# Will this change to a Trainium2 kernel pass its check?

The kernel runs 3 model parts in a row (pythia410, gru, glmedge) on the 8 cores of one Trainium2 chip. It is written with Tile and Bass and kept as a source tree under src/, which a build step joins into one file. The check builds it, runs it in the instruction-level simulator with the race detector on, and compares the outputs with a reference. The source before the change passes.

## The change

~~~diff
--- a/src/schedule.py
+++ b/src/schedule.py
@@ -126,10 +126,10 @@
     e_loads.out_weights(e, S, w.ei, p.xT_done[4])
     yield 0.0
 ORDER = (
-    "PLPLNLFOPP TFFFTFFFFF FNFFFFFFBL BBBBBBBBBF OBFFFFFFBB BBBFBBFBBF FBFBBBBFBB LBFBBKTFBM BCBBBBFBBB FOFGGGBGGF "
-    "FTCKFFCFFF FGFBFRFBBB GBFBBBBGBB GBBBFGBFRB FBBRGBLBLG BBFRBFBFKF CGKRFRLRFC LFFCFFBFFR FFGBBGRBBB BGBFGBLBBB "
-    "BFFGBRBGFF BLFBBLBBBR BRRBFEBLFE GGEERKFCRF FCEEFRRFGG EEGEFKFFFG FBGBBBRRRB EBREBBGBBR BG",
-    "BERRREBBBE EBBBBRBBBR BBBBBEBERC CERR",
+    "NLPFPLPLOP NTFFTFFFFF FFLFFFFFFB BBBBBBBFBB OBLFFFOFFB FFFBBBBBBB BBFFFBBBFB KBBBTBLFBF CBFFFBBBFB BBBBMFGFBG "
+    "KGGGCTFFFF FCFFFKBGBR BGFBBBFBGG LBBBBBGRBB GBFRFFBBFB BRBFGBBLBF FBKRLCGFFR RFCFFFBFGF BBRFGBGBLB RBBGBFFBBG "
+    "BFBBLGRBLF FFBBBBBRFB RBFBRBEGGR FECECFREFF EEFFERFFGE RFBGGFGGBC BRBRRBKBRB BBKGBREEGB E",
+    "RBRRBBEBBE BBBBRBBLBR BBBBEBEREC EECRR",
 )
 def parts(w):
     chains = dict(P=prepares(w), N=norm(w.L, w.p, w.k, w.ring, w.X, 1), F=fronts(w), B=backs(w), C=close(w), T=late_sends(w), O=others(w), G=gru_steps(w), R=gru_rows(w),
~~~

## Review

The change alters the ORDER strings in src/schedule.py, which set the interleaving of named generator chains. Which files make up src/, and how large is the tree that these chains come from?

~~~text
$ wc -l src/*
    1 src/NAME
  206 src/build.py
   23 src/common/arena.py
   32 src/common/banks.py
   14 src/common/consts.py
   24 src/common/exchange.py
    6 src/common/fold.py
   21 src/common/lanes.py
    8 src/common/names.py
   25 src/common/norms.py
    7 src/common/pe.py
   29 src/common/point.py
   12 src/common/sections.py
   18 src/common/stream.py
   26 src/common/vectors.py
    7 src/common/weave.py
   72 src/glmedge/attend.py
    7 src/glmedge/config.py
   19 src/glmedge/loads.py
   28 src/glmedge/output.py
   23 src/glmedge/plan.py
   40 src/glmedge/prepare.py
   50 src/glmedge/project.py
    7 src/gru/config.py
   15 src/gru/loads.py
   79 src/gru/mlp.py
   18 src/gru/plan.py
   33 src/gru/prepare.py
   40 src/gru/steps.py
   79 src/main.py
   87 src/pythia410/attend.py
   12 src/pythia410/config.py
   22 src/pythia410/down.py
   46 src/pythia410/ln.py
   22 src/pythia410/loads.py
   28 src/pythia410/plan.py
   51 src/pythia410/prepare.py
   32 src/pythia410/qkv.py
   12 src/pythia410/rope.py
   34 src/pythia410/total.py
   34 src/pythia410/up.py
  141 src/schedule.py
 1490 total
~~~

The change touches the ORDER tuple near line 128 of src/schedule.py. What does the code around it do with each letter, and how are the two strings consumed?

~~~text
$ cat -n src/schedule.py | sed -n '90,169p'
90	        yield from e_prepare.keys(w.L, w.e, w.k, w.ring, q)
91	def glm(w):
92	    L, e, k, ring = w.L, w.e, w.k, w.ring
93	    yield from e_project.rms(L, e, w.v, k, ring, w.pid, w.g.yg_in)
94	    yield from e_project.project(L, e, ring)
95	    yield from e_project.rotate(L, e, k, ring)
96	    yield from e_attend.scores(L, e, k, ring)
97	    yield from e_attend.soft(L, e, k, ring)
98	    yield from e_attend.mix(L, e, ring, w.X)
99	    yield from output(L, e, k, ring, w.X, w.S, w.pid, w.y2d)
100	def later_loads(w):
101	    S, p, g, e = w.S, w.p, w.g, w.e
102	    S.lane.wait(p.xs_in[0])
103	    S.longest = 512
104	    loads.up_weights(p, S, w.pi)
105	    S.lane.wait(p.land_in[0])
106	    yield 0.0
107	    loads.down_weights(p, S, w.pi)
108	    yield 0.0
109	    g_loads.recurrent(g, S, w.gi, w.pid)
110	    yield 0.0
111	    loads.columns(p, S, w.pi, w.pid)
112	    for q in range(2):
113	        e_loads.keys(e, S, w.ei, q)
114	    yield 0.0
115	    g_loads.mlp(g, S, w.gi)
116	    yield 0.0
117	    for q in range(2, 6):
118	        e_loads.keys(e, S, w.ei, q)
119	        yield 0.0
120	    e_loads.kv_weights(e, S, w.ei)
121	    yield 0.0
122	    e_loads.values(e, S, w.ei)
123	    yield 0.0
124	    e_loads.q_weights(e, S, w.ei, p.xT_in[4], p.xT_done[3])
125	    yield 0.0
126	    e_loads.out_weights(e, S, w.ei, p.xT_done[4])
127	    yield 0.0
128	ORDER = (
129	    "PLPLNLFOPP TFFFTFFFFF FNFFFFFFBL BBBBBBBBBF OBFFFFFFBB BBBFBBFBBF FBFBBBBFBB LBFBBKTFBM BCBBBBFBBB FOFGGGBGGF "
130	    "FTCKFFCFFF FGFBFRFBBB GBFBBBBGBB GBBBFGBFRB FBBRGBLBLG BBFRBFBFKF CGKRFRLRFC LFFCFFBFFR FFGBBGRBBB BGBFGBLBBB "
131	    "BFFGBRBGFF BLFBBLBBBR BRRBFEBLFE GGEERKFCRF FCEEFRRFGG EEGEFKFFFG FBGBBBRRRB EBREBBGBBR BG",
132	    "BERRREBBBE EBBBBRBBBR BBBBBEBERC CERR",
133	)
134	def parts(w):
135	    chains = dict(P=prepares(w), N=norm(w.L, w.p, w.k, w.ring, w.X, 1), F=fronts(w), B=backs(w), C=close(w), T=late_sends(w), O=others(w), G=gru_steps(w), R=gru_rows(w),
136	                  M=g_prepare.mlp(w.L, w.g, w.v, w.ring), K=glm_keys(w), E=glm(w), L=later_loads(w))
137	    begin(w)
138	    play(chains, ORDER[0])
139	    yield *w.y0d[0:4], *w.y1d[0:2]
140	    play(chains, ORDER[1])
141	    yield w.y0d[4], *w.y1d[2:5], w.y2d
~~~

The 42-file list gives the tree, and the later loads L wait on a lane and on signals such as p.xT_in[4] and p.xT_done[3]. What are chains P, F, B, C, T, O and G in lines 1-80 of src/schedule.py?

~~~text
$ cat -n src/schedule.py | sed -n '1,80p'
1	from src.common.weave import play, run
2	from src.glmedge import attend as e_attend
3	from src.glmedge import loads as e_loads
4	from src.glmedge import prepare as e_prepare
5	from src.glmedge import project as e_project
6	from src.glmedge.output import output
7	from src.gru import loads as g_loads
8	from src.gru import mlp as g_mlp
9	from src.gru import prepare as g_prepare
10	from src.gru import steps
11	from src.gru.config import GROUPS
12	from src.pythia410 import attend, loads, prepare
13	from src.pythia410.down import down
14	from src.pythia410.ln import norm, send, spread, warm
15	from src.pythia410.qkv import qkv
16	from src.pythia410.total import total
17	from src.pythia410.up import up
18	def begin(w):
19	    L, S, Q, k, p, ring = w.L, w.S, w.Q, w.k, w.p, w.ring
20	    loads.tokens(p, S, w.pi, w.pid, 0)
21	    loads.tokens(p, S, w.pi, w.pid, 1)
22	    loads.qkv_weights(p, S, w.pi)
23	    loads.vectors(p, Q, w.pi)
24	    loads.small(p, Q, w.pi)
25	    warm(L, k, ring)
26	    run(norm(L, p, k, ring, w.X, 0))
27	    send(p, w.X, 0)
28	def prepares(w):
29	    L, k, p, ring = w.L, w.k, w.p, w.ring
30	    prepare.qkv(L, p, k, ring)
31	    yield 0.0
32	    prepare.angles(L, p, k, ring)
33	    yield 0.0
34	    prepare.up(L, p, ring)
35	    yield 0.0
36	    prepare.constants(L, p, k)
37	    yield 0.0
38	def others(w):
39	    L, k, v, g, e = w.L, w.k, w.v, w.g, w.e
40	    e_prepare.tables(L, e)
41	    g_loads.vectors(v, w.S, w.gi, w.pid)
42	    e_loads.vectors(v, w.S, w.ei)
43	    e_loads.angles(e, w.S, w.ei)
44	    yield 0.0
45	    v.turn(L, w.ring.take(L.pe), k.ident, k.ready)
46	    yield from g_prepare.state(L, g, v, k, w.ring)
47	    yield from e_prepare.rotation(L, e, k)
48	def fronts(w):
49	    L, p, k, ring = w.L, w.p, w.k, w.ring
50	    yield from spread(L, p, 0)
51	    for c in range(5):
52	        yield from qkv(L, p, k, ring, c)
53	        if c < 4:
54	            yield from spread(L, p, c + 1)
55	        yield from up(L, p, ring, c)
56	        for t in (2 * c, 2 * c + 1):
57	            yield from attend.peaks(L, p, k, ring, t)
58	def backs(w):
59	    L, p, k, ring = w.L, w.p, w.k, w.ring
60	    for c in range(5):
61	        for f in (attend.shift, attend.weights, attend.mix):
62	            for t in (2 * c, 2 * c + 1):
63	                yield from f(L, p, k, ring, t)
64	        yield from attend.turn_mix(L, p, k, ring, c)
65	        yield from down(L, p, ring, w.X, c)
66	def late_sends(w):
67	    for c in range(1, 5):
68	        send(w.p, w.X, c, w.p.recv_in[c - 3] if c > 2 else w.p.land_in[0])
69	        yield 0.0
70	def close(w):
71	    for c in range(5):
72	        yield from total(w.L, w.p, w.k, w.ring, w.X, w.S, c, w.y0d)
73	def gru_steps(w):
74	    for c in range(4):
75	        yield from steps.drive(w.L, w.g, w.k, w.p.xg, w.p.xg_in, c)
76	        for s in (2 * c, 2 * c + 1):
77	            yield from steps.step(w.L, w.g, w.X, s)
78	def gru_rows(w):
79	    L, g, ring = w.L, w.g, w.ring
80	    for n, (s0, s1) in enumerate(GROUPS):
~~~

F holds spread, qkv, up and peaks; B holds shift, weights, mix, turn_mix, down; L runs later_loads. Chains such as F and B share w.L, and the file list names src/common/lanes.py. What do Lane.mark and Lane.wait do, which decides whether a mark can be waited on before it exists?

~~~text
$ grep -rnE . src/common/lanes.py
1:class Lane:
2:    def __init__(self, tc, eng, name):
3:        self.eng, self.sem, self.n, self.seen, self.last = eng, tc.alloc_semaphore(f"lane_{name}"), 0, {}, -1
4:    def mark(self, ins):
5:        at = int(ins.ins.name.split("-")[1])
6:        if at <= self.last:
7:            raise ValueError(f"{ins.ins.name} is marked behind I-{self.last}")
8:        self.last = at
9:        ins.then_inc(self.sem, 1)
10:        self.n += 1
11:        return self.sem, self.n
12:    def wait(self, *marks):
13:        for sem, n in filter(None, marks):
14:            if self.seen.get(sem.num, 0) < n:
15:                self.eng.wait_ge(sem, n)
16:                self.seen[sem.num] = n
17:class Lanes:
18:    def __init__(self, tc, name=""):
19:        nc = tc.nc
20:        for k, eng in (("pe", nc.tensor), ("act", nc.scalar), ("dve", nc.vector), ("pool", nc.gpsimd), ("sp", nc.sync)):
21:            setattr(self, k, Lane(tc, eng, name + k))
~~~

src/schedule.py calls play(chains, ORDER[n]) imported from src/common/weave.py. What does play do with the letters, and what happens to a chain that is exhausted or not finished?

~~~text
$ grep -rnE . src/common/weave.py
1:def run(*stages):
2:    for s in stages:
3:        for _ in s:
4:            pass
5:def play(chains, order):
6:    for letter in order.replace(" ", ""):
7:        next(chains[letter], None)
~~~

play takes one next per letter, and a mark that is still None is not waited on, because Lane.wait drops None. The letter totals of both versions agree, but the thirteenth L moves behind the first section's yield. Where does src/pythia410/plan.py place its tiles, and which marks start as None?

~~~text
$ cat -n src/pythia410/plan.py | sed -n '1,28p'
1	from types import SimpleNamespace
2	from src.common.names import BF16, CORES, F32, P
3	from src.pythia410.config import CH, CHUNKS, D, KT, NT, T
4	def front():
5	    return [("land", (P, 3, CORES, KT, 32), BF16, (0, 3)), ("xT1", (P, KT, CH), BF16, (0, 3)), ("xT0", (P, KT, CH), BF16), ("wqkv", (P, KT, 384), BF16), ("wup", (P, KT, 512), BF16), ("xb", (P, 2, 2, CH), BF16), ("sq", (P, 2, 2, CH), BF16), ("tn", (P, 2, 2, CH), BF16)]
6	def back():
7	    return [("bqkv", (P, 6, 64), F32), ("brow", (1, 3, P), BF16), ("bup", (P, 4), F32), ("bout", (P, 1), F32),
8	            ("vecb", (P, 38), BF16), ("vec", (P, 38), F32), ("cs", (P, 2, 8, NT), BF16), ("st", (P, 2, 2, 6), F32), ("mv", (P, 2, 2), F32), ("rs", (P, 2), F32), 
9	            ("fr", (P, 2, 4, 16), F32), ("m4", (P, 2, 4, 4, 8), F32), ("qb", (P, 2, 4, 64), BF16),
10	            ("wdn", (P, 4, D), BF16), ("wo", (P, D), BF16), ("qk", (66, 4, T), BF16), ("va", (P, NT, 2, 65), BF16),
11	            ("mx", (P, 2, 2, 4), F32), ("nm", (P, 2, 2), BF16), ("xs", (P, CHUNKS, KT, 32), BF16, (0, 4)), ("pT", (P, 4, NT, P), BF16, (1, 5)), ("rc", (P, 2, 2), F32),
12	            ("mix", (P, 2, 2, 64), BF16), ("mixT", (P, 2, CH), BF16), ("hid", (P, 2, 4, CH), BF16),
13	            ("part", (P, CORES, CH), BF16, (1, 5)), ("recv", (P, CORES, CH), BF16),
14	            ("xc", (P, NT, P), BF16), ("y0T", (P, CH), BF16), ("odd", (P, 4, P), BF16), ("rowsT", (P, 2, P), BF16),
15	            ("xg", (P, CORES, 512), BF16)]
16	def place(arena, at):
17	    f, mid = arena.table("p", front(), at, (0, 4))
18	    b, end = arena.table("p", back(), mid, (0, 5))
19	    b["csr"] = arena.place("p_csr", (NT, 2, 1024), BF16, at=arena.at("p_part"), life=(0, 0))
20	    for n, name in enumerate(("xin", "xh")):
21	        b[name] = arena.place("p_" + name, (P, 2, D), BF16, at=arena.at("p_pT") + 4096 * n, life=(0, 0))
22	    m = SimpleNamespace(**f, **b)
23	    m.xT = [m.xT0, m.xT1]
24	    m.xh_done, m.x_in, m.xs_in, m.land_in, m.xT_in, m.xT_done = {}, {}, {}, {}, {}, {}
25	    m.qb_free, m.qk_in, m.v_in, m.nm_in, m.nm_free, m.pT_in, m.pT_free = [None] * 2, {}, {}, {}, [None] * 2, {}, [None] * 4
26	    m.mix_free, m.mixT_in, m.mixT_free, m.xb_free, m.hid_in, m.hid_free = [None] * 2, {}, [None] * 2, [None] * 2, {}, [None] * 2
27	    m.part_in, m.part_sent, m.mix_in, m.recv_in, m.y_read, m.rows_sent, m.xg_in = {}, None, {}, {}, None, (), {}
28	    return m, mid, end
~~~

In the new string the second N comes before the first T, where in the old one it came after the second T. What do norm, send and spread of src/pythia410/ln.py write, and which marks do they set and wait for?

~~~text
$ cat -n src/pythia410/ln.py | sed -n '1,46p'
1	from src.common.names import ALU, BF16, P
2	from src.common.pe import turn
3	from src.pythia410.config import EPS, KT, D
4	def norm(L, m, k, ring, X, j):
5	    pe, act, dve = L.pe, L.act, L.dve
6	    e, n = dve.eng, (P, 32)[j]
7	    x = m.xin[0:n, j, :]
8	    dve.wait(*m.x_in[j])
9	    e.bn_stats(m.st[0:n, j, 0, :], x[:, 0:512])
10	    a = dve.mark(e.bn_stats(m.st[0:n, j, 1, :], x[:, 512:1024]))
11	    dve.wait(a)
12	    a = dve.mark(e.bn_aggr(m.mv[0:n, j, :], m.st[0:n, j].rearrange("p a s -> p (a s)")))
13	    dve.wait(a)
14	    a = dve.mark(e.tensor_scalar(m.rs[0:n, j:j + 1], m.mv[0:n, j, 1:2], EPS, None, op0=ALU.add))
15	    dve.wait(a)
16	    a = dve.mark(e.reciprocal(m.rs[0:n, j:j + 1], m.rs[0:n, j:j + 1]))
17	    act.wait(a)
18	    a = act.mark(act.eng.sqrt(m.rs[0:n, j:j + 1], m.rs[0:n, j:j + 1]))
19	    dve.wait(a)
20	    a = dve.mark(e.tensor_scalar(m.xh[0:n, j, :], x, m.mv[0:n, j, 0:1], m.rs[0:n, j:j + 1], op0=ALU.subtract, op1=ALU.mult))
21	    yield 0.0
22	    bank = ring.take(pe)
23	    pe.wait(a, k.ready)
24	    tx = bank.bf16(BF16, KT, n)
25	    for i in range(KT):
26	        ins = turn(pe, tx[:, i, :], m.xh[0:n, j, i:D:KT], k.ident)
27	    m.xh_done[j] = b = pe.mark(ins)
28	    act.wait(b)
29	    for i, c in enumerate(range(4) if j == 0 else (4,)):
30	        m.xs_in[c] = act.mark(act.eng.copy(m.xs[:, c], tx[:, :, 32 * i:32 * i + 32]))
31	    bank.free = (m.xs_in[c],)
32	    yield 0.3
33	def warm(L, k, ring):
34	    bank = ring.take(L.pe)
35	    L.pe.wait(k.ready)
36	    for _ in range(16):
37	        ins = L.pe.eng.matmul(bank.f32(4, P), k.ident[:], k.ones[:].unsqueeze(1).to_broadcast([P, 4, P]), start=True, stop=True)
38	    bank.free = (L.pe.mark(ins),)
39	def send(m, X, c, *after):
40	    m.land_in[c], _ = X.xhat.gather(m.land[:, c % 3], m.xs[:, c], "R p k t -> S p R k t", m.xs_in[c], *after)
41	def spread(L, m, c):
42	    dve = L.dve
43	    dve.wait(m.land_in[c], m.xT_done.get(c - 2))
44	    dst = m.xT[c % 2][:].rearrange("p k (r t) -> p r k t", t=32)
45	    m.xT_in[c] = dve.mark(dve.eng.tensor_copy(dst, m.land[:, c % 3]))
46	    yield 0.0
~~~

xs_in[4] comes from the second step of norm, and csr lies on part, xin and xh on pT. What guards part and recv, which exist once each, in src/pythia410/down.py?

~~~text
$ cat -n src/pythia410/down.py | sed -n '1,22p'
1	from src.common.names import CORES, P
2	from src.common.pe import chain
3	from src.pythia410.config import CH
4	def down(L, m, ring, X, c):
5	    pe, act, r = L.pe, L.act, c % 2
6	    for dd in range(CORES // 2):
7	        bank = ring.take(pe)
8	        s = bank.f32(2, CH)
9	        pe.wait(m.mixT_in[c], m.hid_in[c], *m.wdn_in)
10	        for a in range(2):
11	            cols = slice((2 * dd + a) * P, (2 * dd + a + 1) * P)
12	            ins = chain(pe, s[:, a, :], [(m.wo[:, cols], m.mixT[:, r, :])] + [(m.wdn[:, i, cols], m.hid[:, r, i, :]) for i in range(4)])
13	            if a == 0:
14	                yield 0.62
15	        b = pe.mark(ins)
16	        act.wait(b, m.part_sent, m.cs_in)
17	        m.part_in[c] = act.mark(act.eng.copy(m.part[:, 2 * dd:2 * dd + 2, :], s))
18	        bank.free = (m.part_in[c],)
19	        yield 0.62
20	    m.mixT_free[r] = m.hid_free[r] = b
21	    m.recv_in[c], m.part_sent = X.part.swap(m.recv[:], m.part[:], "R p S t -> S p R t", m.part_in[c], m.xg_in.get(c - 1))
22	    yield 0.0
~~~

The single recv tile is named in src/pythia410/plan.py line 13. When does total of src/pythia410/total.py read recv, and which marks does it set?

~~~text
$ cat -n src/pythia410/total.py | sed -n '1,34p'
1	from src.common.names import ACT, ALU, BF16, CORES, P
2	from src.common.pe import turn
3	from src.pythia410.config import CH
4	def total(L, m, k, ring, X, S, c, y0d):
5	    pe, act, dve = L.pe, L.act, L.dve
6	    bank = ring.take(pe)
7	    s = bank.f32(CH)
8	    pe.wait(m.xc_in, m.recv_in[c])
9	    for j in range(2):
10	        pe.eng.matmul(s[:, j * P:(j + 1) * P], m.xc[:, 2 * c + j, :], k.ident[:], start=(j == 0), stop=False)
11	    for i in range(CORES):
12	        ins = pe.eng.matmul(s, k.ident[:], m.recv[:, i, :], start=False, stop=(i == CORES - 1))
13	    a = pe.mark(ins)
14	    if c < 4:
15	        dve.wait(a)
16	        o = dve.mark(dve.eng.tensor_scalar(m.odd[:, c, :], s[:, 1:CH:2], m.bout[:], None, op0=ALU.add))
17	        m.xg_in[c], m.odd_sent = X.odd.gather(m.xg[:, :, c * P:(c + 1) * P], m.odd[:, c, :], "R p t -> S p R t", o)
18	        act.wait(o)
19	    act.wait(a, m.y_read)
20	    y = act.mark(act.eng.activation(m.y0T[:], s, ACT.Identity, bias=m.bout[:]))
21	    bank.free = (y,)
22	    yield 1.1
23	    bank = ring.take(pe)
24	    pe.wait(y)
25	    out = bank.bf16(BF16, 2, P)
26	    for j in range(2):
27	        ins = turn(pe, out[:, j, :], m.y0T[:, j * P:(j + 1) * P], k.ident)
28	    m.y_read = b = pe.mark(ins)
29	    act.wait(b, *m.rows_sent)
30	    r = act.mark(act.eng.copy(m.rowsT[:], out))
31	    bank.free = (r,)
32	    dst = y0d[c].rearrange("(j p) (r c) -> p j r c", p=P, c=P)
33	    m.rows_sent = S.store(dst[:, :, 0, :], m.rowsT[:], r), X.first.send("y0", lambda rank: dst[:, :, rank, :], m.rowsT[:], r)
34	    yield 0.13
~~~

The plan starts nm_free, pT_free, mix_free and mixT_free with None, so a missing mark is a skipped wait. Which guards do peaks, shift, weights and mix in src/pythia410/attend.py set and wait for, relative to xin and xh under pT?

~~~text
$ cat -n src/pythia410/attend.py | sed -n '1,80p'
1	from src.common.names import ACT, ALU, AX, BF16, P
2	from src.common.pe import turn
3	from src.pythia410.config import SCALE
4	def peaks(L, m, k, ring, t):
5	    pe, dve, j, ts = L.pe, L.dve, t % 2, slice(t * P, (t + 1) * P)
6	    nk = (t + 1) * P
7	    n_c = -(-nk // 512)
8	    for h in range(2):
9	        for c in range(n_c):
10	            n = min(512, nk - c * 512)
11	            bank = ring.take(pe)
12	            s = bank.f32(n)
13	            pe.wait(m.qk_in[t])
14	            ins = pe.eng.matmul(s, m.qk[0:64, h, ts], m.qk[0:64, 2 + h, c * 512:c * 512 + n], start=True, stop=(c < n_c - 1))
15	            if c == n_c - 1:
16	                ins = pe.eng.matmul(s[:, n - P:n], k.ident[:], k.mask[:, 0, :], start=False, stop=True)
17	            a = pe.mark(ins)
18	            dve.wait(a, m.nm_free[j])
19	            if n_c == 1:
20	                b = dve.mark(dve.eng.tensor_reduce(m.nm[:, j, h:h + 1], s, axis=AX.X, op=ALU.max, negate=True))
21	            else:
22	                b = dve.mark(dve.eng.tensor_reduce(m.mx[:, j, h, c:c + 1], s, axis=AX.X, op=ALU.max))
23	            bank.free = (b,)
24	            if n_c > 1 and c == n_c - 1:
25	                dve.wait(b)
26	                b = dve.mark(dve.eng.tensor_reduce(m.nm[:, j, h:h + 1], m.mx[:, j, h, 0:n_c], axis=AX.X, op=ALU.max, negate=True))
27	            m.nm_in[t] = b
28	            yield 0.03 + n * 0.0005
29	def shift(L, m, k, ring, t):
30	    pe, act, j, ts = L.pe, L.act, t % 2, slice(t * P, (t + 1) * P)
31	    bank = ring.take(pe)
32	    pe.wait(m.nm_in[t])
33	    out = bank.bf16(BF16, P)[64:66, :]
34	    m.nm_free[j] = a = pe.mark(turn(pe, out, m.nm[:, j, :], k.ident))
35	    act.wait(a)
36	    m.nm_in[t] = act.mark(act.eng.copy(m.qk[64:66, 0:2, ts], out.unsqueeze(1).to_broadcast([2, 2, P])))
37	    bank.free = (m.nm_in[t],)
38	    yield 0.07
39	def weights(L, m, k, ring, t):
40	    pe, act, ts = L.pe, L.act, slice(t * P, (t + 1) * P)
41	    for h in range(2):
42	        slot = 2 * (t % 2) + h
43	        for j0 in range(0, t + 1, 4):
44	            jn = min(4, t + 1 - j0)
45	            bank = ring.take(pe)
46	            s = bank.f32(jn, P)
47	            pe.wait(m.nm_in[t], m.ones_in)
48	            for j in range(j0, j0 + jn):
49	                ins = pe.eng.matmul(s[:, j - j0, :], m.qk[0:66, 2 + h, j * P:(j + 1) * P], m.qk[0:66, h, ts], start=True, stop=(j != t))
50	                if j == t:
51	                    ins = pe.eng.matmul(s[:, j - j0, :], k.ident[:], k.mask[:, 1, :], start=False, stop=True)
52	            a = pe.mark(ins)
53	            act.wait(a, m.pT_free[slot], m.xh_done[0], m.xh_done[1])
54	            m.pT_in[slot] = act.mark(act.eng.activation(m.pT[:, slot, j0:j0 + jn, :], s, ACT.Exp, scale=SCALE))
55	            bank.free = (m.pT_in[slot],)
56	            yield 0.06 * jn
57	def mix(L, m, k, ring, t):
58	    pe, dve, r = L.pe, L.dve, t % 2
59	    bank = ring.take(pe)
60	    o = bank.f32(2, 65)
61	    for h in range(2):
62	        slot = 2 * r + h
63	        pe.wait(m.pT_in[slot], m.v_in[t], m.ones_in)
64	        for j in range(t + 1):
65	            ins = pe.eng.matmul(o[:, h, :], m.pT[:, slot, j, :], m.va[:, j, h, :], start=(j == 0), stop=(j == t))
66	        m.pT_free[slot] = a = pe.mark(ins)
67	        if h == 0:
68	            yield 0.055 * (t + 1)
69	    dve.wait(a)
70	    b = dve.mark(dve.eng.reciprocal(m.rc[:, r, :], o[:, :, 64]))
71	    dve.wait(b, m.mix_free[r])
72	    b = dve.mark(dve.eng.tensor_tensor(m.mix[:, r], o[:, :, 0:64], m.rc[:, r, :].unsqueeze(2).to_broadcast([P, 2, 64]), op=ALU.mult))
73	    bank.free = (b,)
74	    m.mix_in[t] = b
75	    yield 0.055 * (t + 1)
76	def turn_mix(L, m, k, ring, c):
77	    pe, dve = L.pe, L.dve
78	    bank = ring.take(pe)
79	    out = bank.bf16(BF16, 2, P)
80	    for j in range(2):
~~~

These lines show order-dependent guards: swap c takes xg_in.get(c-1), which is None unless total(c-1) has run, and peaks(t) waits for nm_free, which shift(t-2) sets. How many steps does qkv in src/pythia410/qkv.py have, and which marks does it use?

~~~text
$ cat -n src/pythia410/qkv.py | sed -n '1,32p'
1	from src.common.names import ALU, BF16, P
2	from src.common.pe import chain, turn
3	from src.pythia410.config import KT
4	from src.pythia410.rope import rope
5	def qkv(L, m, k, ring, c):
6	    pe, act, dve = L.pe, L.act, L.dve
7	    add, ready = dve.eng.tensor_tensor, []
8	    for j in range(2):
9	        t = 2 * c + j
10	        bank = ring.take(pe)
11	        pe.wait(m.xT_in[c], m.wqkv_ready)
12	        m.wqkv_done = a = pe.mark(chain(pe, bank.f32(384), [(m.xT[c % 2][:, i, j * P:(j + 1) * P], m.wqkv[:, i, :]) for i in range(KT)]))
13	        s = bank.f32(6, 64)
14	        dve.wait(a, m.qb_free[j], m.bqkv_in)
15	        r = dve.mark(add(m.fr[:, j], s[:, 0:4, 0:16], m.bqkv[:, 0:4, 0:16], op=ALU.add))
16	        q = dve.mark(add(m.qb[:, j, :, 16:64], s[:, 0:4, 16:64], m.bqkv[:, 0:4, 16:64], op=ALU.add))
17	        m.v_in[t] = dve.mark(add(m.va[:, t, :, 0:64], s[:, 4:6, :], m.bqkv[:, 4:6, :], op=ALU.add))
18	        bank.free = (m.v_in[t],)
19	        ready.append((q, rope(L.pool, m, t, j, r)))
20	        yield 1.5
21	    for j in range(2):
22	        t = 2 * c + j
23	        bank = ring.take(pe)
24	        pe.wait(*ready[j])
25	        tq = bank.bf16(BF16, 4, P)
26	        for i in range(4):
27	            ins = turn(pe, tq[0:64, i, :], m.qb[:, j, i, :], k.ident)
28	        m.qb_free[j] = b = pe.mark(ins)
29	        act.wait(b)
30	        m.qk_in[t] = act.mark(act.eng.copy(m.qk[0:64, :, t * P:(t + 1) * P], tq[0:64]))
31	        bank.free = (m.qk_in[t],)
32	        yield 0.25
~~~

The file src/pythia410/up.py holds up, which each F chunk runs between qkv and peaks. How many steps does up have, and which marks guard xb, hid and xT_done?

~~~text
$ cat -n src/pythia410/up.py | sed -n '1,34p'
1	from math import pi, sqrt
2	from src.common.names import ACT, ALU, P
3	from src.common.pe import chain
4	from src.pythia410.config import CH, KT
5	A = sqrt(2 / pi)
6	def up(L, m, ring, c):
7	    pe, act, dve = L.pe, L.act, L.dve
8	    for hh in range(2):
9	        bank = ring.take(pe)
10	        s = bank.f32(2, CH)
11	        pe.wait(m.xT_in[c], m.wup_ready)
12	        for a in range(2):
13	            h = 2 * hh + a
14	            ins = chain(pe, s[:, a, :], [(m.wup[:, i, h:512:4], m.xT[c % 2][:, i, :]) for i in range(KT)])
15	            if a == 0:
16	                yield 1.0
17	        done = pe.mark(ins)
18	        m.xT_done[c] = done
19	        y, q, t = m.xb[:, hh], m.sq[:, hh], m.tn[:, hh]
20	        act.wait(done, m.xb_free[hh])
21	        for f, o in ((ACT.Identity, y), (ACT.Square, q)):
22	            for a in range(2):
23	                ins = act.eng.activation(o[:, a, :], s[:, a, :], f, bias=m.bup[:, 2 * hh + a:2 * hh + a + 1], scale=0.5)
24	        e = act.mark(ins)
25	        bank.free = (e,)
26	        dve.wait(e)
27	        x = dve.mark(dve.eng.tensor_scalar(q, q, 8 * 0.044715 * A, 2 * A, op0=ALU.mult, op1=ALU.add))
28	        dve.wait(x)
29	        x = dve.mark(dve.eng.tensor_tensor(q, q, y, op=ALU.mult))
30	        act.wait(x)
31	        x = act.mark(act.eng.activation(t, q, ACT.Tanh))
32	        dve.wait(x, m.hid_free[c % 2])
33	        m.xb_free[hh] = m.hid_in[c] = dve.mark(dve.eng.scalar_tensor_tensor(m.hid[:, c % 2, 2 * hh:2 * hh + 2, :], t, 1.0, y, op0=ALU.add, op1=ALU.mult))
34	        yield 1.0
~~~

Counting F, B, C, T: nm, hid, recv and land guards still exist in the new order, for example shift(0) is B1 after F12, and swap 1 is B40 after C1. The file src/gru/prepare.py, src/gru/loads.py, rope and the GROUPS values stay unread.

## Verdict

1. The change permutes emission order in ORDER. Letter totals agree; only the thirteenth L crosses the section boundary. Waits name earlier marks (lanes.py 12-16), so one risk is a missing or partial mark.
2. recv: down.py 21 drops the guard if total(c-1) is late. Swaps are B20, 40, 64, 88, 116; B40 follows C1, B64 C3, B88 C5, B116 C7, and each total follows its swap. Closed.
3. nm: peaks 2 to 9 first write it at F24, 26, 38, 42, 55, 59, 72, 78, after B1, 2, 21, 22, 41, 42, 65, 66. Each shift follows its finished peaks, for example B89 after F75 and B90 after F81. Closed.
4. hid: F34, F51 and F67 follow B20, B40 and B64. Closed.
5. land: T3 follows B20, T4 follows B40; N2 precedes T4. Closed.
6. The q weights: L12 follows F49 and F53. The out weights: L13 follows F69.
7. gru/prepare.py, gru/loads.py, GROUPS and rope were not read, so they remain open with low weight. Likely passes.

Forecast: passes.

## The check

~~~text
tile_stack_pythia410_gru_glmedge.py: 40 modules, 1325 lines
Relative error of output 0 in the simulator: 3.752e-03
Relative error of output 1 in the simulator: 5.029e-03
Relative error of output 2 in the simulator: 5.997e-03
1 passed
~~~

## What the pass rests on

The changed kernel passed, as the answer said; gru/prepare.py, gru/loads.py, rope and GROUPS were not read. The best candidate is the xg_in wait of the swap in src/pythia410/down.py line 21, since recv exists once. Do other lines in src/ read or guard recv, recv_in or xg_in?

~~~text
$ grep -rnE 'recv|xg_in' src
src/gru/steps.py:3:def drive(L, m, k, xg, xg_in, c):
src/gru/steps.py:5:    pe.wait(xg_in[c], m.bank_free[c % 2], m.bcol_in, *m.win_in, k.ready)
src/schedule.py:68:        send(w.p, w.X, c, w.p.recv_in[c - 3] if c > 2 else w.p.land_in[0])
src/schedule.py:75:        yield from steps.drive(w.L, w.g, w.k, w.p.xg, w.p.xg_in, c)
src/pythia410/down.py:21:    m.recv_in[c], m.part_sent = X.part.swap(m.recv[:], m.part[:], "R p S t -> S p R t", m.part_in[c], m.xg_in.get(c - 1))
src/pythia410/total.py:8:    pe.wait(m.xc_in, m.recv_in[c])
src/pythia410/total.py:12:        ins = pe.eng.matmul(s, k.ident[:], m.recv[:, i, :], start=False, stop=(i == CORES - 1))
src/pythia410/total.py:17:        m.xg_in[c], m.odd_sent = X.odd.gather(m.xg[:, :, c * P:(c + 1) * P], m.odd[:, c, :], "R p t -> S p R t", o)
src/pythia410/plan.py:13:            ("part", (P, CORES, CH), BF16, (1, 5)), ("recv", (P, CORES, CH), BF16),
src/pythia410/plan.py:27:    m.part_in, m.part_sent, m.mix_in, m.recv_in, m.y_read, m.rows_sent, m.xg_in = {}, None, {}, {}, None, (), {}
src/glmedge/output.py:8:    pe.wait(m.mixg_in, m.wo_in)
src/glmedge/attend.py:71:    m.mixg_in, m.mixb_sent = X.mix.gather(m.mixg[:], m.mixb[:].rearrange("p g b -> p (g b)"), "R p x -> S p R x", a)
~~~

Does the library describe whether remote writes count for RaceCondition?

~~~text
$ grep -rnE 'RaceCondition|race_detect|RaceDetect' lib/concourse
(library or docs, not printed)
~~~

The lines with recv or recv_in are schedule.py 68, plan.py 13 and 27, total.py 8 and 12 and down.py 21; recv itself is read at total.py 12, so the read's release to other cores is the xg gather at total.py 17. The library's race detector names sender clocks, so remote order is likely tracked. Does the kernel fail once the swap stops waiting for xg_in?

recv exists once per core and swap c on any core writes it on all cores. The xg_in[c-1] wait in down.py line 21 shows that each core has finished the recv read of total(c-1). In the new order swap 1 is B40, after C1, while G1, which waits for xg_in[0] on PE, is emitted after the B39 marks that swap 1 waits for. Without the wait, swap 1 on one core is not ordered after the total(0) matmuls of another, so a data race on recv should be reported.

~~~diff
--- a/src/pythia410/down.py
+++ b/src/pythia410/down.py
@@ -18,6 +18,6 @@
         bank.free = (m.part_in[c],)
         yield 0.62
     m.mixT_free[r] = m.hid_free[r] = b
-    m.recv_in[c], m.part_sent = X.part.swap(m.recv[:], m.part[:], "R p S t -> S p R t", m.part_in[c], m.xg_in.get(c - 1))
+    m.recv_in[c], m.part_sent = X.part.swap(m.recv[:], m.part[:], "R p S t -> S p R t", m.part_in[c])
     yield 0.0
 
~~~

Data race: the race detector should raise RaceCondition on p_recv, between a remote swap write of chunk 1 and the PE matmul reads of total(0) at src/pythia410/total.py line 12.

~~~text
tile_stack_pythia410_gru_glmedge.py: 40 modules, 1325 lines
E   concourse.bass_interp.WorkerRaceCondition: Worker process crashed during simulation: 1 (exit code 1), 2 (exit code 1), 3 (exit code 1), 4 (exit code 1), 5 (exit code 1), 6 (exit code 1), 7 (exit code 1), 8 (exit code 1)
E   Worker 1 raised bass_rust.RaceCondition: Multi-core race on timed_kernel/p_recv_142: prior op issued by core 0, current op issued by core 5 (detected on core 0)
E   WRITE(timed_kernel/p_recv_142) without proper synchronization with prior op READ(timed_kernel/p_recv_142) which is core 0 PE instruction #361, but this WRITE is only synchronized with core 0 PE instructions through #313.
E   Prior Instruction I-1096 :  PE Matmult out=[dt.float32@bank0_set:[[512, 128], [1, 256]]] in=[dt.bfloat16@timed_kernel/p_recv_142_set+1280:[[2048, 128], [1, 256]], dt.bfloat16@timed_kernel/k_ident_101_set:[[128, 128], [1, 128]]] start_tensor_calc=False stop_tensor_calc=False tile_size=(128, 128) tile_position=(0, 0)  layer=timed_kernel
E   Current Instruction I-1271 :  PL RemoteDMABroadcastHostgenTriggerAnt wait:S[lane_act]>=44 out=[dt.bfloat16@timed_kernel/p_recv_142_set:[[2048, 128], [1, 2048]]] in=[dt.bfloat16@timed_kernel/p_part_141_set:[[2048, 128], [1, 2048]]] contiguous_bytes=512 remote_sem=147 remote_sem_name=part_arrive1 local_sem_update=SyncUpdate(sync_type='semaphore', id=149, ant_name='part_sent1', update_mode='sem-add-imm', update_value=16, update_reg=None) src_stride_d=512 src_stride_i=262144 src_stride_j=0 dst_stride_s=512 dst_stride_i=262144 dst_stride_j=0 dim_i=128 dim_j=1 dst_shared=False cce=0 cce_dtype=0 replica_group_size=8 port_peer_only=False  layer=timed_kernel
E   Prior READ AP: PhysicalAccessPattern(ap=[[2048, 128], [1, 256]], offset=1280, dtype=dt.bfloat16, dynamic_ap_info=None, memref='timed_kernel/p_recv_142', memsetref='timed_kernel/p_recv_142_set', shape_register=None, bass_ap=None)
E   Current WRITE AP: PhysicalAccessPattern(ap=[[2048, 128], [1, 256]], offset=1280, dtype=dt.bfloat16, dynamic_ap_info=None, memref='timed_kernel/p_recv_142', memsetref='timed_kernel/p_recv_142_set', shape_register=None, bass_ap=None)
E   Shadow view of prior READ:717
E   Shadow view of current WRITE:717
E   Prior Instruction Traceback:
E     File "test_sim_stack_pythia410_gru_glmedge.py", line 1161, in test_tile_stack_pythia410_gru_glmedge
E       _rtest()
E     File "test_sim_stack_pythia410_gru_glmedge.py", line 867, in test_tile_stack_pythia410_gru_glmedge
E       _ret = tile_stack_pythia410_gru_glmedge_kernel(tc, ins, outs)
E     File "src/main.py:44, in tile_stack_pythia410_gru_glmedge_kernel
E       store(tc, w, schedule__parts(w), tensors)
E     File "src/main.py:63, in store
E       rows = next(parts)
E     File "src/schedule.py:138, in schedule__parts
E       common_weave__play(chains, schedule__ORDER[0])
E     File "src/common/weave.py:7, in common_weave__play
E       next(chains[letter], None)
E     File "src/schedule.py:72, in schedule__close
E       yield from pythia410_total__total(w.L, w.p, w.k, w.ring, w.X, w.S, c, w.y0d)
E     File "src/pythia410/total.py:12, in pythia410_total__total
E       ins = pe.eng.matmul(s, k.ident[:], m.recv[:, i, :], start=False, stop=(i == common_names__CORES - 1))
E   Current Instruction Traceback:
E     File "test_sim_stack_pythia410_gru_glmedge.py", line 1161, in test_tile_stack_pythia410_gru_glmedge
E       _rtest()
E     File "test_sim_stack_pythia410_gru_glmedge.py", line 867, in test_tile_stack_pythia410_gru_glmedge
E       _ret = tile_stack_pythia410_gru_glmedge_kernel(tc, ins, outs)
E     File "src/main.py:44, in tile_stack_pythia410_gru_glmedge_kernel
E       store(tc, w, schedule__parts(w), tensors)
E     File "src/main.py:63, in store
E       rows = next(parts)
E     File "src/schedule.py:138, in schedule__parts
E       common_weave__play(chains, schedule__ORDER[0])
E     File "src/common/weave.py:7, in common_weave__play
E       next(chains[letter], None)
E     File "src/schedule.py:65, in schedule__backs
...
E       ins = g.remote_dma_broadcast_einops(dst, src, remote_sem=self.arrive[i], local_sem=self.sent[i], **how)
E     File "concourse/bass.py", line 830, in remote_dma_broadcast_einops
E   (The other workers' errors are in this exception's `raised`, and on stderr.)
1 failed
~~~

## Why

The reordered ORDER in src/schedule.py passed. One guard that this pass rests on belongs to the single tile recv: in src/pythia410/down.py line 21, swap c takes xg_in.get(c - 1), which src/pythia410/total.py line 17 sets after the recv matmuls of total(c-1). In the new order C1, C3, C5 and C7 precede B40, B64, B88 and B116, so swaps 1 to 4 find the mark. With the wait removed, the run raised RaceCondition on p_recv: a swap write issued by core 5 was not ordered after a PE read on core 0 from total.py line 12. The runs do not isolate the guards on nm, hid and land, nor the thirteenth L's move. To carry away: here overwriting recv across cores held with the wait on the gather that follows its read, and raced without it.

Read before the verdict: src/schedule.py:90-169, src/schedule.py:1-80, src/pythia410/plan.py:1-28, src/pythia410/ln.py:1-46, src/pythia410/down.py:1-22, src/pythia410/total.py:1-34, src/pythia410/attend.py:1-80, src/pythia410/qkv.py:1-32, src/pythia410/up.py:1-34.
